# Will this change to a Trainium2 kernel pass its check?

The kernel runs 3 model parts in a row (nemotron, olmoe, olmo) on the 8 cores of one Trainium2 chip. It is written with Tile and Bass and kept as a source tree under src/, which a build step joins into one file. The check builds it, runs it in the instruction-level simulator with the race detector on, and compares the outputs with a reference. The source before the change passes.

## The change

~~~diff
--- a/src/common/stream.py
+++ b/src/common/stream.py
@@ -9,6 +9,7 @@
     into: object = None
     piece: int | None = None
 SHORT = 2048
+PORTION = 4096
 class Loads(list):
     def take(self, area, name, src, piece=None):
         tile = area.tile([*src.shape], BF16, name)
@@ -18,22 +19,26 @@
         return self.take(area, name, weights.rearrange("(p k) c -> p k c", k=n), piece)
 def short(loads):
     return [one._replace(piece=SHORT) for one in loads]
+def portions(load, limit):
+    into, src = load.tile[:] if load.into is None else load.into, load.src
+    row = 2
+    for n in into.shape[2:]:
+        row *= n
+    step = max(1, limit // row)
+    cuts = [slice(k, min(k + step, into.shape[1])) for k in range(0, into.shape[1], step)]
+    return [load._replace(src=src[:, cut], into=into[:, cut]) for cut in cuts]
 class Stream:
     def __init__(self, tc):
         self.tc, self.issued = tc, 0
         self.lanes = [tc.alloc_semaphore(f"lane{k}") for k in range(LANES)]
         self.latest = {}
-        self.light = tc.alloc_semaphore("light")
-        tc.nc.sync.sem_inc(self.light, 1)
-    def stop(self, engine):
-        engine.sem_inc(self.light, -1)
-    def resume(self, engine):
-        engine.sem_inc(self.light, 1)
     def aside(self, loads):
         for one in loads:
             self.tc.nc.scalar.dma_start(out=one.tile[:] if one.into is None else one.into, in_=one.src)
-    def issue(self, name, loads, after=(), depth=None):
-        sync, done, count, history = self.tc.nc.sync, {}, Counter(), []
+    def issue(self, name, loads, after=(), ahead=None):
+        sync, done, count, under_way = self.tc.nc.sync, {}, Counter(), []
+        if ahead:
+            loads = [cut for one in loads for cut in ([one] if isinstance(one, list) else portions(one, PORTION))]
         with self.tc.tile_critical(name=f"load_{name}", done=done) as section:
             for entry in loads:
                 together = entry if isinstance(entry, list) else [entry]
@@ -41,16 +46,14 @@
                 self.issued += 1
                 if count[lane]:
                     sync.wait_ge(lane, count[lane])
-                if depth and len(history) >= depth:
-                    sync.wait_ge(*history[-depth])
-                if depth:
-                    sync.wait_ge(self.light, 1)
+                if ahead and len(under_way) >= ahead:
+                    sync.wait_ge(*under_way.pop(0))
                 for one in together:
                     into = one.tile[:] if one.into is None else one.into
                     cut = {} if one.piece is None else {"max_dma_last_dim": one.piece}
                     sync.dma_start(out=into, in_=one.src, **cut).then_inc(lane, 16)
                 count[lane] += 16 * len(together)
-                history.append((lane, count[lane]))
+                under_way.append((lane, count[lane]))
                 landed = {one.tile[:].tensor.name: one.tile for one in together}
                 done[lane, count[lane]] = self.latest[lane] = [*landed.values()]
         wait_for(self.tc, section, after, "DMA engines reserved for the exchange")
--- a/src/nemotron/schedule.py
+++ b/src/nemotron/schedule.py
@@ -12,9 +12,8 @@
     norm1.center_rows(L)
     L.keep_warm("c")
     L.w_up = {}
-    cuts = [(n, r, r + 2) for n in range(NO) for r in range(0, CORES, 2)]
-    loads = [*weights.k_q_v(L), *weights.out_proj(L), weights.second_norm(L), *weights.up_proj(L, *cuts)]
-    L.stream.issue("nemotron_first", loads, depth=3)
+    loads = weights.k_q_v(L) + weights.out_proj(L) + weights.up_proj(L, (0, 0, 2), (0, 2, 4), (0, 4, 6))
+    L.stream.issue("nemotron_first", [*loads, weights.second_norm(L)])
 def attend(L):
     norm1.norm1_transposed(L)
     constants.double_trig(L)
@@ -30,14 +29,17 @@
     with L.exchange.block(HEADS, [head.mix.every for head in L.heads], barrier="mix"):
         attention.attention(L)
 def project_and_share(L):
+    second_head = L.exchange.sends_into(L.heads[1].mix.every)
+    L.stream.issue("nemotron_second", weights.up_proj(L, (0, 6, 8), (1, 0, 1)), after=second_head)
     norm2.gains2(L)
     oproj.project_out(L)
     area = L.area("x2")
     L.x2 = [Box(f"x2_{n}", [128, T], BF16, L.mid, area) for n in range(NO)]
     L.part = Box("part", [2, 2, T], BF16, L.mid, L.mid, stacked=True)
     with L.exchange.block(NO + 1, [box.every for box in (*L.x2, L.part)], barrier="x2"):
-        oproj.send_x2(L)
-    L.stream.issue("nemotron_down", weights.down_proj(L), depth=3)
+        last = oproj.send_x2(L)
+    cuts = [(1, 1, 2)] + [(1, r, r + 2) for r in range(2, CORES, 2)] + [(2, r, r + 2) for r in range(0, CORES, 2)]
+    L.stream.issue("nemotron_third", weights.up_proj(L, *cuts) + weights.down_proj(L), after=[last])
 def up_projection(L):
     L.keep_warm("up")
     norm2.scale2(L, 0)
--- a/src/olmoe/config.py
+++ b/src/olmoe/config.py
@@ -18,7 +18,7 @@
 SCORE_SCALE = 0.088388348
 NEG = -1.0e30
 BARRIER = "olmoe"
-WARM = {"x": 6, "gain": 1, "rms": 6, "q": 6, "sums": 8, "rows": 16, "x2": 40, "up": 8, "hidden": 46}
+WARM = {"x": 6, "gain": 1, "rms": 6, "q": 0, "sums": 8, "rows": 16, "x2": 40, "up": 8, "hidden": 46}
 SHARDS = {name: BY_COLUMN for name in ("w_q", "w_k", "w_v")} | {
     "w_o": BY_ROW, "g_qn": BY_ENTRY, "g_kn": BY_ENTRY, "w_gate": BY_MATRIX, "w_up": BY_MATRIX,
     "w_down": ("core_a", None, ("core_b", "hbm")),
--- a/src/olmoe/schedule.py
+++ b/src/olmoe/schedule.py
@@ -16,7 +16,7 @@
     L.stream.issue("olmoe_q_k", [weights.row_loads(L)] + short(L.attention_loads[:2]))
 def second_loads(L, x):
     L.gate_up = {}
-    L.stream.issue("olmoe_first", L.attention_loads[2:] + weights.gate_up_loads(L, 0), after=x.sent)
+    L.stream.issue("olmoe_first", L.attention_loads[2:] + weights.gate_up_loads(L, 0), after=x.sent, ahead=2)
 def attend(L, x):
     L.sums = Box("sums", [2, T], F32, L.attention, L.inbox, stacked=True)
     L.x2 = L.inbox.tile([T, D], BF16, "x2")
@@ -44,14 +44,14 @@
         L.keep_warm("sums")
         attention.norm_factors(L)
         attention.attend(L)
-        L.stream.issue("olmoe_gate", weights.gate_up_loads(L, 1, ("w_gate",)))
+        L.stream.issue("olmoe_gate", weights.gate_up_loads(L, 1, ("w_gate",)), ahead=2)
         outproj.send_partial_rows(L)
         constants.spread_gates(L)
         constants.spread_expert_gain(L)
         routing.assign_slots(L)
         routing.slots_on_partitions(L)
         overflow.count_tokens(L)
-        L.stream.issue("olmoe_up", weights.gate_up_loads(L, 1, ("w_up",)))
+        L.stream.issue("olmoe_up", weights.gate_up_loads(L, 1, ("w_up",)), ahead=2)
         L.keep_warm("rows")
         outproj.send_residual_rows(L, x)
         L.keep_warm("x2")
@@ -67,7 +67,7 @@
     experts.gather_tokens(L)
     experts.token_rms(L)
     experts.gate_up_half(L, 0, wait=lambda: None)
-    L.stream.issue("olmoe_down", weights.down_loads(L))
+    L.stream.issue("olmoe_down", weights.down_loads(L), ahead=2)
     routing.slot_scales(L)
     experts.gate_up_half(L, 1, wait=lambda: L.keep_warm("up"))
     experts.hidden_rows(L)
~~~

## Review

The diff removes Stream.stop, Stream.resume and the semaphore light, changes issue's keyword depth to ahead, and adds portions, which cuts a load along its second axis, in src/common/stream.py. Which lines of src/ still use stop, resume, light, depth, short or stream.issue, and which callers would the change leave behind?

~~~text
$ grep -rnE '\.stop\(|\.resume\(|light|depth=|short\(|stream\.|sends_into|send_x2|Stream\(' src
src/nemotron/schedule.py:17:    L.stream.issue("nemotron_first", loads, depth=3)
src/nemotron/schedule.py:39:        oproj.send_x2(L)
src/nemotron/schedule.py:40:    L.stream.issue("nemotron_down", weights.down_proj(L), depth=3)
src/nemotron/weights.py:11:    L.stream.issue("nemotron_x", [Load(tile, x[b], into=tile[0:TH]) for b, tile in enumerate(L.x)])
src/nemotron/weights.py:20:    L.stream.aside(
src/nemotron/oproj.py:22:def send_x2(L):
src/common/handover.py:12:        return self.exchange.sends_into(self.tile)
src/common/layer.py:10:        self.stream, self.exchange = Stream(tc), Exchange(tc)
src/common/stream.py:19:def short(loads):
src/common/stream.py:26:        self.light = tc.alloc_semaphore("light")
src/common/stream.py:27:        tc.nc.sync.sem_inc(self.light, 1)
src/common/stream.py:29:        engine.sem_inc(self.light, -1)
src/common/stream.py:31:        engine.sem_inc(self.light, 1)
src/common/stream.py:35:    def issue(self, name, loads, after=(), depth=None):
src/common/stream.py:47:                    sync.wait_ge(self.light, 1)
src/common/exchange.py:111:    def sends_into(self, tile):
src/common/exchange.py:115:        return no_wait_for(self.tc, inst, self.sends_into(tile), why)
src/olmoe/overflow.py:63:                L.stream.aside([Load(w, L.ins[n][e].rearrange("(c p j) f -> c p j f", c=2, j=8)[c])])
src/olmoe/overflow.py:80:            L.stream.aside([Load(w, src, into=w[:, 0:4])])
src/olmoe/schedule.py:16:    L.stream.issue("olmoe_q_k", [weights.row_loads(L)] + short(L.attention_loads[:2]))
src/olmoe/schedule.py:19:    L.stream.issue("olmoe_first", L.attention_loads[2:] + weights.gate_up_loads(L, 0), after=x.sent)
src/olmoe/schedule.py:47:        L.stream.issue("olmoe_gate", weights.gate_up_loads(L, 1, ("w_gate",)))
src/olmoe/schedule.py:54:        L.stream.issue("olmoe_up", weights.gate_up_loads(L, 1, ("w_up",)))
src/olmoe/schedule.py:70:    L.stream.issue("olmoe_down", weights.down_loads(L))
src/olmo/schedule.py:38:    L.stream.issue("olmo_q", [weights.row_loads(L)] + short(L.qkv_loads[:1]))
src/olmo/schedule.py:41:    L.stream.issue("olmo_early_keys", loads, after=halves.sent)
src/olmo/schedule.py:44:    L.stream.issue("olmo_cache", loads)
src/olmo/schedule.py:67:    L.stream.issue("olmo_gate_up", weights.w_o_gate_up_loads(L))
src/olmo/schedule.py:74:    L.stream.issue("olmo_down", weights.down_loads(L))
src/olmo/out.py:26:    landed = [*sum(L.stream.latest.values(), []), L.row_b, L.row_g, *[box.every for box in boxes], L.z_all, L.d_all]
~~~

The result showed no caller of stop or resume in src/, and depth= passed in a call only at nemotron/schedule.py lines 17 and 40, both replaced by the diff. From the hunks in that file: where do the tiles of nemotron_first, nemotron_second and nemotron_third get their place in the order, and what stands around each issue?

~~~text
$ cat -n src/nemotron/schedule.py | sed -n '1,80p'
1	from src.common.base import BF16, CORES
2	from src.common.exchange import Box, Sent
3	from src.nemotron import attention, constants, ffn, finish, norm1, norm2, oproj, qkv, weights
4	from src.nemotron.config import GROUPS, HEADS, KT, LATE_BLOCKS, NO, T, XC
5	def start(L):
6	    weights.load_inputs(L)
7	    constants.ones_under(L, 0, L.nc.vector)
8	    constants.make_selectors(L)
9	    constants.ones_under(L, 1, L.nc.gpsimd)
10	    constants.make_constants(L)
11	    L.keep_warm("x")
12	    norm1.center_rows(L)
13	    L.keep_warm("c")
14	    L.w_up = {}
15	    cuts = [(n, r, r + 2) for n in range(NO) for r in range(0, CORES, 2)]
16	    loads = [*weights.k_q_v(L), *weights.out_proj(L), weights.second_norm(L), *weights.up_proj(L, *cuts)]
17	    L.stream.issue("nemotron_first", loads, depth=3)
18	def attend(L):
19	    norm1.norm1_transposed(L)
20	    constants.double_trig(L)
21	    qkv.project_k(L, 0, XC)
22	    norm1.stats(L)
23	    norm1.rope_columns(L)
24	    qkv.project_k(L, XC, KT)
25	    attention.make_heads(L)
26	    constants.make_late_constants(L)
27	    oproj.copy_own_columns(L)
28	    norm1.norm1_stats(L)
29	    constants.make_selections(L)
30	    with L.exchange.block(HEADS, [head.mix.every for head in L.heads], barrier="mix"):
31	        attention.attention(L)
32	def project_and_share(L):
33	    norm2.gains2(L)
34	    oproj.project_out(L)
35	    area = L.area("x2")
36	    L.x2 = [Box(f"x2_{n}", [128, T], BF16, L.mid, area) for n in range(NO)]
37	    L.part = Box("part", [2, 2, T], BF16, L.mid, L.mid, stacked=True)
38	    with L.exchange.block(NO + 1, [box.every for box in (*L.x2, L.part)], barrier="x2"):
39	        oproj.send_x2(L)
40	    L.stream.issue("nemotron_down", weights.down_proj(L), depth=3)
41	def up_projection(L):
42	    L.keep_warm("up")
43	    norm2.scale2(L, 0)
44	    between = {
45	        4: lambda: norm2.scale2(L, 1),
46	        8: lambda: finish.fetch_residual(L),
47	        11: lambda: norm2.norm2_sums(L),
48	        12: lambda: norm2.norm2_stats(L),
49	        13: lambda: norm2.scale2(L, 2),
50	        17: lambda: norm2.norm2_rows(L),
51	    }
52	    ffn.up(L, between)
53	def down_projection(L, x):
54	    L.recv = [L.sums.tile([128, CORES, T], BF16, f"recv{g}") for g in range(GROUPS)]
55	    finish.results(L)
56	    L.exchange.open(4 + len(LATE_BLOCKS) + 1, (*L.recv, L.late, x.tile), barrier="sum")
57	    downs = [ffn.Down(L, g) for g in range(2)]
58	    steps = L.exchange.scatter_by_steps(*[(L.recv[g][:], downs[g].part[:]) for g in range(2)])
59	    for down in downs:
60	        down.by_hand()
61	        next(steps)
62	    next(steps, None)
63	    down = ffn.Down(L, 2)
64	    for cut in down.by_block():
65	        L.exchange.scatter((L.recv[2][:, :, cut], down.part[:, :, cut]))
66	def finish_layer(L, x):
67	    finish.transpose_residual(L)
68	    for a in range(2):
69	        for g in range(2):
70	            finish.reduce_block(L, g, a)
71	    finish.hand_over(L, x)
72	    for a in range(2):
73	        finish.reduce_block(L, 2, a)
74	    finish.collect(L, Sent(L.exchange))
75	    L.exchange.close()
~~~

The grep placed Stream.issue at src/common/stream.py line 35 and the diff changes its body. Which semaphore does each load use, and what does done declare to the section?

~~~text
$ cat -n src/common/stream.py | sed -n '1,70p'
1	from collections import Counter
2	from typing import NamedTuple
3	from src.common.base import BF16
4	from src.common.order import wait_for
5	LANES = 10
6	class Load(NamedTuple):
7	    tile: object
8	    src: object
9	    into: object = None
10	    piece: int | None = None
11	SHORT = 2048
12	class Loads(list):
13	    def take(self, area, name, src, piece=None):
14	        tile = area.tile([*src.shape], BF16, name)
15	        self.append(Load(tile, src, piece=piece))
16	        return tile
17	    def matrix(self, area, name, weights, n, piece=None):
18	        return self.take(area, name, weights.rearrange("(p k) c -> p k c", k=n), piece)
19	def short(loads):
20	    return [one._replace(piece=SHORT) for one in loads]
21	class Stream:
22	    def __init__(self, tc):
23	        self.tc, self.issued = tc, 0
24	        self.lanes = [tc.alloc_semaphore(f"lane{k}") for k in range(LANES)]
25	        self.latest = {}
26	        self.light = tc.alloc_semaphore("light")
27	        tc.nc.sync.sem_inc(self.light, 1)
28	    def stop(self, engine):
29	        engine.sem_inc(self.light, -1)
30	    def resume(self, engine):
31	        engine.sem_inc(self.light, 1)
32	    def aside(self, loads):
33	        for one in loads:
34	            self.tc.nc.scalar.dma_start(out=one.tile[:] if one.into is None else one.into, in_=one.src)
35	    def issue(self, name, loads, after=(), depth=None):
36	        sync, done, count, history = self.tc.nc.sync, {}, Counter(), []
37	        with self.tc.tile_critical(name=f"load_{name}", done=done) as section:
38	            for entry in loads:
39	                together = entry if isinstance(entry, list) else [entry]
40	                lane = self.lanes[self.issued % LANES]
41	                self.issued += 1
42	                if count[lane]:
43	                    sync.wait_ge(lane, count[lane])
44	                if depth and len(history) >= depth:
45	                    sync.wait_ge(*history[-depth])
46	                if depth:
47	                    sync.wait_ge(self.light, 1)
48	                for one in together:
49	                    into = one.tile[:] if one.into is None else one.into
50	                    cut = {} if one.piece is None else {"max_dma_last_dim": one.piece}
51	                    sync.dma_start(out=into, in_=one.src, **cut).then_inc(lane, 16)
52	                count[lane] += 16 * len(together)
53	                history.append((lane, count[lane]))
54	                landed = {one.tile[:].tensor.name: one.tile for one in together}
55	                done[lane, count[lane]] = self.latest[lane] = [*landed.values()]
56	        wait_for(self.tc, section, after, "DMA engines reserved for the exchange")
~~~

The grep placed send_x2 at src/nemotron/oproj.py line 22, and the diff assigns its result to last and passes it on as after. What does send_x2 return?

~~~text
$ cat -n src/nemotron/oproj.py | sed -n '1,60p'
1	from src.common.base import ALU, BF16, CORES
2	from src.common.constants import clear
3	from src.common.matmul import chain, open_with
4	from src.common.routes import copy_own
5	from src.nemotron.config import HEADS, NO, T, TH
6	from src.nemotron.norm1 import by_block
7	def copy_own_columns(L):
8	    L.x_own = L.mid.tile([128, 2, 384], BF16, "x_own")
9	    clear(L.nc.gpsimd, L.x_own[:])
10	    columns = lambda me: L.x[me // 4][0:TH, :, 384 * (me % 4) : 384 * (me % 4 + 1)]
11	    copy_own(L.tc, lambda me: [(L.x_own[0:TH], columns(me))])
12	def project_out(L):
13	    L.x2_ps = [L.bank("x2", n) for n in range(NO)]
14	    tile = lambda n: slice(n * 128, (n + 1) * 128)
15	    for n, ps in enumerate(L.x2_ps):
16	        open_with(L.nc, by_block(ps), [L.x_own[:, a, tile(n)] for a in range(2)], L.ident[:, 0 : T // 2])
17	    L.keep_warm("w_o")
18	    for h, n in ((0, 0), (0, 1), (0, 2), (1, 0), (2, 0), (1, 1), (2, 1), (1, 2), (2, 2)):
19	        mix = L.heads[h].mix.every
20	        pairs = [(L.w_o[h][:, r, tile(n)], mix[:, r, :]) for r in range(CORES)]
21	        L.exchange.chain(L.x2_ps[n][:, 0:T], mix, pairs, start=False, stop=h == HEADS - 1, packed=True)
22	def send_x2(L):
23	    nc = L.nc
24	    sq = L.mid.tile([128, NO, T], BF16, "x2sq")
25	    sums = L.bank("sums")
26	    for n, ps in enumerate(L.x2_ps):
27	        last = nc.vector.tensor_tensor(out=L.x2[n].mine[:], in0=ps[:, 0:T], in1=L.c_bc[:], op=ALU.add)
28	        L.exchange.share(L.x2[n])
29	    for n in range(NO):
30	        x2c = L.x2[n].mine[:]
31	        nc.vector.tensor_tensor(out=sq[:, n, :], in0=x2c, in1=x2c, op=ALU.mult)
32	        pairs = [(L.unit_cols[:, i, :], src) for i, src in enumerate((x2c, sq[:, n, :]))]
33	        chain(nc, sums[:, 0:T], pairs, start=n == 0, stop=n == NO - 1, packed=True)
34	    high, low = L.part.mine[:, 0, :], L.part.mine[:, 1, :]
35	    nc.scalar.copy(out=high, in_=sums[0:2, 0:T])
36	    nc.vector.tensor_tensor(out=low, in0=sums[0:2, 0:T], in1=high, op=ALU.subtract)
37	    L.exchange.share(L.part)
38	    return last
~~~

schedule.py shows three issues after the change; stream.py shows that issue restarts count and that done maps lane and count to tiles; send_x2 returns the last x2 write on nc.vector (oproj.py 27, 38). From up_proj and down_proj in the diff: in which areas do these tiles lie?

~~~text
$ cat -n src/nemotron/weights.py | sed -n '1,75p'
1	from src.common.base import BF16, CORES
2	from src.common.constants import LN_EXP, clear
3	from src.common.stream import Load, Loads
4	from src.nemotron.config import D, DOWN_CUTS, HEADS, KT, NO, ROT, T, TH, TQ, XB, XC
5	def by_partition(w):
6	    return w.rearrange("(b p c) f -> p b c f", b=XB, p=128)
7	def load_inputs(L):
8	    nc, ins, x_area, early = L.nc, L.ins, L.area("x"), L.area("early")
9	    L.x = [x_area.tile([TH + 1, 2, D // XB], BF16, f"x{b}") for b in range(XB)]
10	    x = ins["x"].rearrange("(a p) (b f) -> b p a f", p=TH, b=XB)
11	    L.stream.issue("nemotron_x", [Load(tile, x[b], into=tile[0:TH]) for b, tile in enumerate(L.x)])
12	    L.b_row = early.tile([128, D // XB], BF16, "b_row")
13	    L.trig = early.tile([2 * TQ, T // TQ, ROT], BF16, "trig")
14	    L.trig2 = early.tile([2 * TQ, T // TQ, 2, ROT], BF16, "trig2")
15	    L.junk = early.tile([TH, 1024], BF16, "junk")
16	    clear(nc.vector, L.b_row[:])
17	    L.g1 = L.attention.tile([128, KT], BF16, "g1")
18	    g_a, b_a = ins["g_a"][:].rearrange("(b p c) -> p b c", b=XB, p=128), ins["b_a"][:].rearrange("(b f) -> b f", b=XB)
19	    angles = [ins[name].rearrange("(q s) f -> q s f", q=TQ) for name in ("cos", "sin")]
20	    L.stream.aside(
21	        [Load(L.g1, g_a, into=L.g1[:].rearrange("p (b c) -> p b c", b=XB)), Load(L.b_row, b_a, into=L.b_row[0:XB])]
22	        + [Load(L.trig, src, into=L.trig[i * TQ : (i + 1) * TQ]) for i, src in enumerate(angles)]
23	    )
24	    nc.scalar.preload_act_table_set(LN_EXP)
25	def second_norm(L):
26	    L.gb2_rows = rows = L.mid.tile([KT, 2, 128], BF16, "gb2_rows")
27	    source = {name: L.ins[name][:].rearrange("(k p) -> k p", p=128) for name in ("g_m", "b_m")}
28	    return [Load(rows, source[name], into=rows[:, i, :]) for i, name in enumerate(("g_m", "b_m"))]
29	def k_q_v(L):
30	    kv, q, loads = L.area("kv"), L.area("q"), Loads()
31	    w_k, w_q, w_v = (by_partition(L.ins[name]) for name in ("w_k", "w_q", "w_v"))
32	    cuts = [divmod(4 * k, XC) for k in range(KT // 4)]
33	    L.w_k = [loads.take(kv, f"w_k{b}", w_k[:, b]) for b in range(XB)]
34	    L.w_q = [loads.take(q, f"w_q{k}", w_q[:, b, c : c + 4]) for k, (b, c) in enumerate(cuts)]
35	    L.w_v = [loads.take(kv, f"w_v{b}", w_v[:, b]) for b in range(XB)]
36	    return loads
37	def out_proj(L):
38	    area, w_o, loads = L.area("o"), L.ins["w_o"].rearrange("(r h p) f -> h p r f", r=CORES, h=HEADS), Loads()
39	    L.w_o = [loads.take(area, f"w_o{h}", w_o[h]) for h in range(HEADS)]
40	    return loads
41	def up_proj(L, *cuts):
42	    w_up, loads = L.ins["w_up"].rearrange("(r n p) f -> n p r f", r=CORES, n=NO), Loads()
43	    for n, lo, hi in cuts:
44	        tile = loads.take(L.up, f"w_up{n}_{lo}", w_up[n][:, lo:hi])
45	        L.w_up |= {(n, r): tile[:, r - lo] for r in range(lo, hi)}
46	    return loads
47	def down_proj(L):
48	    area, w_down, loads = L.area("down"), L.ins["w_down"].rearrange("(i p) f -> p i f", p=128), Loads()
49	    L.w_down = []
50	    for g, cuts in enumerate(DOWN_CUTS):
51	        columns = w_down[:, :, g * 1024 : (g + 1) * 1024]
52	        L.w_down.append([loads.take(area, f"w_down{g}_{lo}", columns[:, lo:hi]) for lo, hi in zip(cuts, cuts[1:])])
53	    return loads
~~~

stream.py line 37 opens tc.tile_critical with done, keyed by lane and count, and under the change one tile may stand under several keys. Which lines of lib/ define tile_critical and treat done?

~~~text
$ grep -rnE 'tile_critical|\bdone\b' lib/concourse
(library or docs, not printed)
~~~

weights.py 44 puts the w_up tiles in L.up and line 48 w_down in the area down; the diff's cuts still cover every pair. The lib grep pointed to tile_rust.pyi 849 and 854 for tile_critical and done. What does that stub say of lane counts over successive sections and of several keys for one tile?

~~~text
$ cat -n lib/concourse/tile_rust.pyi | sed -n '845,915p'
(library or docs, not printed)
~~~

Open hazards named from printed lines: the order waits of after, the placement of L.up and the area down, and the reader of L.w_up. Which lines of src/ place these areas, define wait_for, and read w_up?

~~~text
$ grep -rnE 'w_up\b|w_down\b|self\.up\b|L\.up\b|def (area|wait_for|no_wait_for|keep_warm|sends_into|block|gate_up_loads|down_loads|row_loads)|"(down|up|kv|q|o|x2|early|x)"|WARM|LANES|alloc_semaphore|gb2_rows|Area\(|\.pool\(|tile_pool' src
src/nemotron/config.py:27:WARM = {"x": 80, "c": 6, "halves": 5, "heads": 4, "last_head": 10, "w_o": 26, "up": 44}
src/nemotron/config.py:28:SHARDS = {name: BY_COLUMN for name in ("w_q", "w_k", "w_v", "w_o", "w_up")} | {"w_down": BY_ROW}
src/nemotron/norm2.py:11:    transpose_all(nc, places, [L.gb2_rows[:, i, :] for i in range(2)], L.ident[0:KT, 0:KT])
src/nemotron/schedule.py:11:    L.keep_warm("x")
src/nemotron/schedule.py:14:    L.w_up = {}
src/nemotron/schedule.py:35:    area = L.area("x2")
src/nemotron/schedule.py:38:    with L.exchange.block(NO + 1, [box.every for box in (*L.x2, L.part)], barrier="x2"):
src/nemotron/schedule.py:42:    L.keep_warm("up")
src/nemotron/constants.py:12:    L.gb = {k: (L.keep if k == "up" else L.attention).tile([128, 128], BF16, f"gb_{k}") for k in ("k", "q", "v", "up")}
src/nemotron/constants.py:15:    for t in (L.gb["k"], L.cols, L.diag, L.gb["q"]):
src/nemotron/constants.py:36:    nc.gpsimd.memset(L.gb["up"][:], 0.0)
src/nemotron/plan.py:3:from src.nemotron.config import WARM
src/nemotron/plan.py:5:    "x": Span(0, 12288),
src/nemotron/plan.py:7:    "kv": Span(22272, 12288),
src/nemotron/plan.py:8:    "q": Span(34560, 18432),
src/nemotron/plan.py:9:    "o": Span(52992, 18432),
src/nemotron/plan.py:10:    "up": Span(71424, 55296),
src/nemotron/plan.py:11:    "early": Span(163584, 6656),
src/nemotron/plan.py:13:    "down": Span(126720, 55296, ("early", "heads")),
src/nemotron/plan.py:17:    "mix": Span(0, 9216, ("x",)),
src/nemotron/plan.py:18:    "x2": Span(12288, 9216, ("u",)),
src/nemotron/plan.py:19:    "h2": Span(22272, 9984, ("kv",)),
src/nemotron/plan.py:20:    "rows2": Span(34560, 3456, ("q",)),
src/nemotron/plan.py:21:    "hidden": Span(38016, 6912, ("q",)),
src/nemotron/plan.py:22:    "sums": Span(52992, 18432, ("o",)),
src/nemotron/plan.py:24:    "resid": Span(12288, 1536, ("x2",)),
src/nemotron/plan.py:31:    "gb2": 3, "x2": (3, 4, 6), "sums": 5, "idle_w_o": 7, "tot": 7, "rep2": 4,
src/nemotron/plan.py:32:    "idle_up": 6, "up": (0, 1, 2, 5, 6), "gains_up": 3,
src/nemotron/plan.py:38:    areas = ("keep", "mid", "attention", "up", "hidden", "sums")
src/nemotron/plan.py:39:    idle_matmuls, idle_columns = WARM, 128
src/nemotron/finish.py:9:    L.early = area.tile([TH, NEXT_G, 128], BF16, "early")
src/nemotron/attention.py:67:    fix = lambda h: correct(L, L.z[h][:, 0:T], gr["q"], h)
src/nemotron/attention.py:79:    gain_columns(L, L.z, "q")
src/nemotron/attention.py:83:    gr["q"] = gain_rows(L, "q")
src/nemotron/weights.py:8:    nc, ins, x_area, early = L.nc, L.ins, L.area("x"), L.area("early")
src/nemotron/weights.py:10:    x = ins["x"].rearrange("(a p) (b f) -> b p a f", p=TH, b=XB)
src/nemotron/weights.py:26:    L.gb2_rows = rows = L.mid.tile([KT, 2, 128], BF16, "gb2_rows")
src/nemotron/weights.py:30:    kv, q, loads = L.area("kv"), L.area("q"), Loads()
src/nemotron/weights.py:38:    area, w_o, loads = L.area("o"), L.ins["w_o"].rearrange("(r h p) f -> h p r f", r=CORES, h=HEADS), Loads()
src/nemotron/weights.py:42:    w_up, loads = L.ins["w_up"].rearrange("(r n p) f -> n p r f", r=CORES, n=NO), Loads()
(117 lines in all)
~~~

The stub gave only the signature, so the count and multi-key questions stay open. plan.py 10 and 13 place up at 71424 for 55296 bytes and down at 126720, so up ends where down begins. From done= in stream.py 37: which doc lines state the rules for done, lane counts and reuse?

~~~text
$ grep -rnE 'done ?=|done\[|`done`|tile_critical.*(semaphore|wait|order|done)|done.*tile_critical' docs
(library or docs, not printed)
~~~

The diff sets WARM q to 0 in src/olmoe/config.py, and keep_warm, called with names such as "sums" and "x2" in the diff's context lines of src/olmoe/schedule.py, is likely its reader; the first grep put Stream's creation at src/common/layer.py 10. What does that file do with a count of 0 and with areas?

~~~text
$ cat -n src/common/layer.py | sed -n '1,75p'
1	from src.common.base import F32
2	from src.common.constants import Constants
3	from src.common.exchange import Exchange
4	from src.common.matmul import Warm
5	from src.common.stream import Stream
6	class Program:
7	    def __init__(self, tc, ins, outs, arena):
8	        self.tc, self.nc, self.arena = tc, tc.nc, arena
9	        self.ins, self.outs = ins, outs
10	        self.stream, self.exchange = Stream(tc), Exchange(tc)
11	        self.constants = Constants(tc.nc, arena.area("constants"))
12	        self.warm = Warm(tc.nc, self.constants)
13	class Layer:
14	    name = None
15	    areas = ()
16	    rings = ()
17	    idle = "idle"
18	    idle_matmuls, idle_columns = {}, 512
19	    def __init__(self, program, out):
20	        self.tc, self.nc, self.arena = program.tc, program.nc, program.arena
21	        self.stream, self.exchange, self.warm = program.stream, program.exchange, program.warm
22	        self.constants = program.constants
23	        self.ident, self.ident_f, self.ones, self.ones_f = self.constants.squares
24	        prefix = self.name + "_"
25	        self.ins = {k.removeprefix(prefix): v for k, v in program.ins.items() if k.startswith(prefix)}
26	        self.out = out
27	        for span in self.areas:
28	            setattr(self, span, self.area(span))
29	        for ring in self.rings:
30	            setattr(self, ring, self.arena.ring(f"{self.name}.{ring}"))
31	    def area(self, span):
32	        return self.arena.area(f"{self.name}.{span}")
33	    def bank(self, name, k=None, dtype=F32, shape=None):
34	        return self.arena.bank(f"{self.name}.{name}", k, dtype, shape)
35	    def keep_warm(self, name, behind=None):
36	        own = f"idle_{name}"
37	        at = own if f"{self.name}.{own}" in self.arena.plan.banks else self.idle
38	        if self.idle_matmuls[name]:
39	            ps = getattr(self, at).tile([128, 512], F32, "warm") if at in self.rings else self.bank(at)
40	            self.warm(self.idle_matmuls[name], ps, self.idle_columns, behind)
41	def input_shards(**layers):
42	    return {f"{layer}_{name}": axes for layer, shards in layers.items() for name, axes in shards.items()}
~~~

Answers: 02-tile.md 147 says a tile under several keys needs all of them and values count from section entry; layer.py 38 skips a count of 0. Open: portions on real shapes, and after. Which loads do the olmoe calls build, and what do sends_into and wait_for return and order?

~~~text
$ grep -rnE 'Load\(|loads\.(take|matrix)\(|loads = |attention_loads|def (wait_for|no_wait_for|sends_into|gate_up_loads|down_loads|row_loads|sent)|self\.sends|\.sends\b|add_manual_dep|add_dep|L\.w_up\[|return .*(sent|insts|sends)' src
src/nemotron/schedule.py:16:    loads = [*weights.k_q_v(L), *weights.out_proj(L), weights.second_norm(L), *weights.up_proj(L, *cuts)]
src/nemotron/weights.py:11:    L.stream.issue("nemotron_x", [Load(tile, x[b], into=tile[0:TH]) for b, tile in enumerate(L.x)])
src/nemotron/weights.py:21:        [Load(L.g1, g_a, into=L.g1[:].rearrange("p (b c) -> p b c", b=XB)), Load(L.b_row, b_a, into=L.b_row[0:XB])]
src/nemotron/weights.py:22:        + [Load(L.trig, src, into=L.trig[i * TQ : (i + 1) * TQ]) for i, src in enumerate(angles)]
src/nemotron/weights.py:28:    return [Load(rows, source[name], into=rows[:, i, :]) for i, name in enumerate(("g_m", "b_m"))]
src/nemotron/weights.py:30:    kv, q, loads = L.area("kv"), L.area("q"), Loads()
src/nemotron/weights.py:33:    L.w_k = [loads.take(kv, f"w_k{b}", w_k[:, b]) for b in range(XB)]
src/nemotron/weights.py:34:    L.w_q = [loads.take(q, f"w_q{k}", w_q[:, b, c : c + 4]) for k, (b, c) in enumerate(cuts)]
src/nemotron/weights.py:35:    L.w_v = [loads.take(kv, f"w_v{b}", w_v[:, b]) for b in range(XB)]
src/nemotron/weights.py:38:    area, w_o, loads = L.area("o"), L.ins["w_o"].rearrange("(r h p) f -> h p r f", r=CORES, h=HEADS), Loads()
src/nemotron/weights.py:39:    L.w_o = [loads.take(area, f"w_o{h}", w_o[h]) for h in range(HEADS)]
src/nemotron/weights.py:42:    w_up, loads = L.ins["w_up"].rearrange("(r n p) f -> n p r f", r=CORES, n=NO), Loads()
src/nemotron/weights.py:44:        tile = loads.take(L.up, f"w_up{n}_{lo}", w_up[n][:, lo:hi])
src/nemotron/weights.py:48:    area, w_down, loads = L.area("down"), L.ins["w_down"].rearrange("(i p) f -> p i f", p=128), Loads()
src/nemotron/weights.py:52:        L.w_down.append([loads.take(area, f"w_down{g}_{lo}", columns[:, lo:hi]) for lo, hi in zip(cuts, cuts[1:])])
src/nemotron/ffn.py:15:        (ps, c0), w = where[f], L.w_up[n, r][:, f * 128 : (f + 1) * 128]
src/common/handover.py:11:    def sent(self):
src/common/handover.py:12:        return self.exchange.sends_into(self.tile)
src/common/stream.py:6:class Load(NamedTuple):
src/common/stream.py:15:        self.append(Load(tile, src, piece=piece))
src/common/order.py:2:def wait_for(tc, inst, others, reason):
src/common/order.py:5:        tc.add_manual_dep(inst, one.ins.name, info, reason=reason)
src/common/order.py:6:def no_wait_for(tc, inst, others, reason):
src/common/exchange.py:28:        self.sends = {}
src/common/exchange.py:48:        self.sends.setdefault(dst.tensor.name, []).append(self.cc.last_trigger)
src/common/exchange.py:111:    def sends_into(self, tile):
src/common/exchange.py:112:        return self.sends[tile[:].tensor.name]
src/common/exchange.py:115:        return no_wait_for(self.tc, inst, self.sends_into(tile), why)
src/olmoe/overflow.py:63:                L.stream.aside([Load(w, L.ins[n][e].rearrange("(c p j) f -> c p j f", c=2, j=8)[c])])
src/olmoe/overflow.py:80:            L.stream.aside([Load(w, src, into=w[:, 0:4])])
src/olmoe/schedule.py:15:    L.attention_loads = weights.attention_loads(L)
src/olmoe/schedule.py:16:    L.stream.issue("olmoe_q_k", [weights.row_loads(L)] + short(L.attention_loads[:2]))
src/olmoe/schedule.py:19:    L.stream.issue("olmoe_first", L.attention_loads[2:] + weights.gate_up_loads(L, 0), after=x.sent)
src/olmoe/weights.py:5:def row_loads(L):
src/olmoe/weights.py:10:        return Load(L.rows[name], src)
src/olmoe/weights.py:12:    loads = [rows16("g_a", [128], ins["g_a"].rearrange("(a f) -> a f", a=ROWS))]
src/olmoe/weights.py:15:    loads += [Load(L.gqk_row, ins[g][:].unsqueeze(0), into=L.gqk_row[:, i]) for i, g in enumerate(("g_qn", "g_kn"))]
src/olmoe/weights.py:19:def attention_loads(L):
src/olmoe/weights.py:20:    area, loads = L.area("qkvo"), Loads()
src/olmoe/weights.py:21:    L.w_q, L.w_k, L.w_v = (loads.matrix(area, name, L.ins[name], KT) for name in ("w_q", "w_k", "w_v"))
(64 lines in all)
~~~

sends_into returns the recorded sends of a tensor (exchange.py 48, 112) and wait_for adds manual dependencies (order.py 5); what fills heads[1]'s entry stays open. weights.py 21 shows three-axis loads. Do the remaining olmoe loads have matching second axes in src and into, so portions covers each whole tile?

~~~text
$ cat -n src/olmoe/weights.py | sed -n '1,60p'
1	from src.common.base import BF16
2	from src.common.rows import ROWS
3	from src.common.stream import Load, Loads
4	from src.olmoe.config import DC, HL, KT, X, XC, XT
5	def row_loads(L):
6	    ins, area = L.ins, L.area("rows")
7	    L.rows = {}
8	    def rows16(name, shape, src):
9	        L.rows[name] = area.tile([ROWS, *shape], BF16, f"rows_{name}")
10	        return Load(L.rows[name], src)
11	    by_eight = "(a j) f -> a (j f)"
12	    loads = [rows16("g_a", [128], ins["g_a"].rearrange("(a f) -> a f", a=ROWS))]
13	    loads += [rows16(name, [8 * 64], ins[name].rearrange(by_eight, a=ROWS)) for name in ("cos", "sin")]
14	    L.gqk_row = area.tile([1, 2, DC], BF16, "gqk_row")
15	    loads += [Load(L.gqk_row, ins[g][:].unsqueeze(0), into=L.gqk_row[:, i]) for i, g in enumerate(("g_qn", "g_kn"))]
16	    loads.append(rows16("gates", [8 * X], ins["gates"].rearrange(by_eight, a=ROWS)))
17	    loads.append(rows16("g_m", [2, 64], ins["g_m"].rearrange("(c a f) -> a c f", c=2, a=ROWS)))
18	    return loads
19	def attention_loads(L):
20	    area, loads = L.area("qkvo"), Loads()
21	    L.w_q, L.w_k, L.w_v = (loads.matrix(area, name, L.ins[name], KT) for name in ("w_q", "w_k", "w_v"))
22	    L.w_o = loads.take(area, "w_o", L.ins["w_o"].rearrange("(h p) c -> p h c", h=HL))
23	    return loads
24	def gate_up_loads(L, c, names=("w_gate", "w_up")):
25	    if "w_gate" in names:
26	        L.gate_up_area = L.area("second" if c else "first")
27	    loads = Loads()
28	    for n in names:
29	        source = L.ins[n].rearrange("x (c p j) f -> x c p j f", c=2, j=8)
30	        for e in range(XC):
31	            L.gate_up[n, e, c] = loads.take(L.gate_up_area, f"{n}{e}_{c}", source[e, c])
32	    return loads
33	def down_loads(L):
34	    area, loads, L.w_down = L.area("down"), Loads(), {}
35	    for x in range(XT):
36	        src = L.ins["w_down"][x].rearrange("(p k) d -> p k d", k=4)
37	        n = 4 if x < XT - 1 else 2
38	        for i in range(0, 4, n):
39	            tile = loads.take(area, f"w_down{x}_{i}", src[:, i : i + n])
40	            L.w_down |= {(x, i + j): tile[:, j] for j in range(n)}
41	    return loads
~~~

Yes: the loads in olmoe/weights.py 21-41 have three axes with the same second axis in src and tile, so portions covers each tile. Still open are the cross-section reuse of lanes in detail and who records sends for heads[1]. Does the check on the changed kernel find a fault in either?

## Verdict

1. The change removes light, drops the depth limit in nemotron, splits nemotron's up loads over three sections, and cuts olmoe loads into portions with two under way.
2. Removed names: the grep over src/ shows no caller of stop or resume, and depth= at nemotron/schedule.py 17 and 40, both replaced.
3. Several portions fill one tile. By 02-tile.md 147, a tile that stands under more than one key counts as finished only once every one of those values is reached, so a reader does not start early. Slices are disjoint along axis 1, and olmoe/weights.py 21-41 give matching axes.
4. Lanes: values count from the section's entry (02-tile.md 147). Within a section, stream.py 42-43 still waits before a lane is used again. The ordering of a lane between sections was not read in detail and is weighed as open, likely safe.
5. Memory: up begins at 71424 and is 55296 long, so it ends at 126720, where down begins (plan.py 10, 13). The new cuts cover the same (n, r) pairs; ffn.py 15 reads by pair.
6. Order: send_x2 returns the write of the last x2 tile on nc.vector (oproj.py 27, 38), traced before the third issue. nemotron_second waits for sends_into(heads[1]), recorded at exchange.py 48; the record for heads[1] was not read and stays open, likely present after attention. Both issues precede the readers in up_projection.
7. WARM q of 0 is skipped (layer.py 38).
8. A cycle of waits weighs most; none was found, so the kernel likely passes.

Forecast: passes.

## The check

~~~text
tile_stack_nemotron_olmoe_olmo_b.py: 50 modules, 2651 lines
Relative error of output 0 in the simulator: 6.282e-03
Relative error of output 1 in the simulator: 7.243e-03
Relative error of output 2 in the simulator: 8.837e-03
1 passed
~~~

## What the pass rests on

The check passed, so neither open point produced a fault. With depth gone, stream.py's wait on count[lane] is what orders a second entry on a lane in nemotron_first. From the doc lines found by the grep for done: what does Tile require or supply when a lane serves twice within a section?

~~~text
$ cat -n docs/trainium-docs/programming-models/02-tile.md | sed -n '136,166p'
(library or docs, not printed)
~~~

By 02-tile.md 157, for a semaphore listed in done=, Tile raises the value of each wait_ge in the body by what the semaphore had reached when the section began, and holds an increment back till the section before has reached its full count, which closes the lane question between sections. Does the race detector find the reuse of a lane in nemotron_first without its wait?

The wait on count[lane] keeps two entries of one section from raising the same lane at once. The change drops depth from nemotron_first, so that wait alone holds a second entry on a lane back: the section has likely 17 entries on 10 lanes (2 w_k, the w_q, 2 w_v, the w_o, 3 w_up and the second norm). Without it in that section, increments of the later load can meet the value 16 meant for the earlier tile, which should be a semaphore race.

~~~diff
--- a/src/common/stream.py
+++ b/src/common/stream.py
@@ -44,7 +44,7 @@
                 together = entry if isinstance(entry, list) else [entry]
                 lane = self.lanes[self.issued % LANES]
                 self.issued += 1
-                if count[lane]:
+                if count[lane] and name != "nemotron_first":
                     sync.wait_ge(lane, count[lane])
                 if ahead and len(under_way) >= ahead:
                     sync.wait_ge(*under_way.pop(0))
~~~

Semaphore race: the race detector should report SemaphoreRace on a lane semaphore, where a wait for an early load of nemotron_first can be met by increments of a later load on the same lane.

~~~text
tile_stack_nemotron_olmoe_olmo_b.py: 50 modules, 2651 lines
E   concourse.bass_interp.WorkerRaceCondition: Worker process crashed during simulation: 1 (exit code 1), 2 (exit code 1), 3 (exit code 1), 4 (exit code 1), 5 (exit code 1), 6 (exit code 1), 7 (exit code 1), 8 (exit code 1)
E   Worker 1 raised bass_rust.SemaphoreRace: SP (I-297) increments semaphore 103:lane2 from 16 to 32 and is not ordered after PE (I-7494)'s wait for it >= 16, which can be met by SP (I-287) (incremented it to 16) and also by this update: on hardware the wait may pass after either.
E   (The other workers' errors are in this exception's `raised`, and on stderr.)
1 failed
~~~

## Why

In src/common/stream.py, issue still makes the sync engine wait for count[lane] before a lane takes a second entry of the same section. The change drops depth from nemotron_first, and the changed kernel passed. With that wait skipped in this section alone, the race detector reported SemaphoreRace on lane2: SP raised it from 16 to 32, not ordered after PE's wait for at least 16, which either of two increments could meet. This isolates the lane wait in nemotron_first; no run isolates the portions, the later sections' after lists or the olmoe limit of two. To carry away: where nemotron_first used a lane more than once, the kernel held with the wait on the lane's earlier count in place, and raced when, in the changed source, that wait was taken away.

Read before the verdict: src/nemotron/schedule.py:1-80, src/common/stream.py:1-70, src/nemotron/oproj.py:1-60, src/nemotron/weights.py:1-75, lib/concourse/tile_rust.pyi:845-915, src/common/layer.py:1-75, src/olmoe/weights.py:1-60.
